# Will this change to a Trainium2 kernel pass its check?

The kernel runs 3 model parts in a row (ditl, mixerb, mamba370) on the 8 cores of one Trainium2 chip. It is written with Tile and Bass and kept as a source tree under src/, which a build step joins into one file. The check builds it, runs it in the instruction-level simulator with the race detector on, and compares the outputs with a reference. The source before the change passes.

## The change

~~~diff
--- a/src/common/setup.py
+++ b/src/common/setup.py
@@ -3,7 +3,7 @@
     ("one", [128, 128], F32), ("id32", [128, 128], F32), ("id", [128, 128], BF16), 
     ("ones", [128, 128], BF16), ("sel", [128, 48], BF16), ("fold32", [128, 32], F32),
     ("blk3", [128, 3, 32], F32), ("blk4", [128, 4, 32], F32), ("blkr", [128, 3, 32], F32), ("mhalf", [128, 4], F32),
-    ("zero", [128, 128], F32), ("mask32", [128, 128], F32), ("mask", [128, 128], BF16), ("junk", [128, 4], F32), ("epsr", [1, 132], F32),
+    ("zero", [128, 128], F32), ("mask32", [128, 128], F32), ("mask", [128, 128], BF16), ("junk", [128, 4], F32), ("heard", [128, 8, 4], F32), ("epsr", [1, 132], F32),
 ]
 def first(k, c):
     t, g, v, p0, d0 = k.t, k.pool, k.dve, c.pool, c.dve
--- a/src/ditl/attention.py
+++ b/src/ditl/attention.py
@@ -1,7 +1,7 @@
 from src.common import exchange
 from src.common.kit import ACT, ALU, AX, bf16, f32
-T_AT, A_AT = (1, 2, 4, 6), (3, 5, 7, 8)
-M_AT, C_AT, X_AT = (1, 2, 3, 4), (7, 8, 11, 12), (10, 14)
+T_AT, A_AT = (1, 2, 6, 8), (5, 7, 9, 10)
+M_AT, C_AT, X_AT = (1, 2, 3, 4), (5, 6, 11, 12), (10, 14)
 T_BANK = (4, 7)
 def scores(k, c, half):
     t, p = k.t, k.pe
@@ -15,7 +15,7 @@
     c.pe += 4
     c.scores = c.pe - 3
 def weigh(k, c, half, between, behind):
-    t, p, v, a0, d0 = k.t, k.pe, k.dve, c.act, c.dve
+    t, p, v, p0, a0, d0 = k.t, k.pe, k.dve, c.pe, c.act, c.dve
     g = lambda n: getattr(t, n + str(half))
     mx, sm, rc, mix, pr, pT = *(g(n) for n in ("mx", "sm", "rc", "mix")), t.pr, t.pT
     def maximum(u):
@@ -59,14 +59,15 @@
     for u in range(4):
         maximum(u)
         exponential(u)
-    c.act, c.dve = a0 + 4, d0 + 4
+    c.act = a0 + 4
+    behind(k, c)
+    transposed(0), transposed(1), copied(0), copied(1)
+    c.pe, c.dve = p0 + 2, d0 + 6
+    c.bank[0:4] = [(k.ACT, a0 + 1 + u) for u in range(4)]
     between(k, c)
-    behind(k, c)
-    p0 = c.pe
-    copied(0), copied(1), normalized(0), copied(2), copied(3), normalized(1)
-    transposed(0), transposed(1), result(0), transposed(2), result(1), transposed(3), result(2), result(3)
-    c.pe, c.dve = p0 + 8, d0 + 14
-    c.bank[0:4] = [(k.ACT, a0 + 1 + u) for u in range(4)]
+    normalized(0), copied(2), copied(3), normalized(1)
+    result(0), transposed(2), result(1), transposed(3), result(2), result(3)
+    c.pe, c.dve = p0 + 10, d0 + 14
     c.bank[4], c.bank[7], c.bank[6] = (k.DVE, d0 + C_AT[2]), (k.DVE, d0 + C_AT[3]), (k.DVE, d0 + 14)
 def prepare(k, c, half):
     t, p, v, a0, d0 = k.t, k.pe, k.dve, c.act, c.dve
--- a/src/ditl/qkv.py
+++ b/src/ditl/qkv.py
@@ -30,18 +30,20 @@
     c.kT = a0 + 1
     c.bank[K] = (k.ACT, a0 + 1)
     query_bias(k, c, 1, p0 + 2)
-def values(k, c):
+def values(k, c, tiles):
     t, p = k.t, k.pe
-    p.wait_ge(*c.bank[V])
-    wait(k, p, cfg.L_WV)
-    wait(k, p, cfg.L_VB)
-    for tt in range(4):
+    if 0 in tiles:
+        p.wait_ge(*c.bank[V])
+        wait(k, p, cfg.L_WV)
+        wait(k, p, cfg.L_VB)
+    for tt in tiles:
         out = f32(k, V)[:, tt * 128:tt * 128 + 128]
         p.matmul(out, lhsT=t.ones[0:1, :], rhs=t.bv[:], start=tt == 0, stop=False)
         for kk in range(8):
             mm = p.matmul(out, lhsT=t.hT[:, kk, tt * 128:tt * 128 + 128], rhs=t.wv[:, kk, :], start=False, stop=kk == 7 and tt == 3)
-    mm.then_inc(k.PE, 1)
-    c.pe = c.values = c.pe + 1
+    if 3 in tiles:
+        mm.then_inc(k.PE, 1)
+        c.pe = c.values = c.pe + 1
 def copy_values(k, c):
     t = k.t
     k.act.wait_ge(k.PE, c.values)
--- a/src/schedule.py
+++ b/src/schedule.py
@@ -1,4 +1,4 @@
-from src.common import setup, stream, warm
+from src.common import exchange, setup, stream, warm
 from src.common.arena import end_of
 from src.common.exchange import ARRIVED, LEFT
 from src.common.kit import ALU, start_counts
@@ -17,7 +17,7 @@
 R3 = (end_of(R2), dplan.RESULT + mplan.WEIGHTS + bplan.WEIGHTS)
 RB = (R2[0], bplan.ACTS)
 REGIONS = [RA, RL, RT, RO, RF, R0, R1, RM, R2, R3, RB]
-ARRIVALS = ["modA", "modB", "mix1a", "mix1b", "mix0a", "mix0b", "h21", "h20", "rs1a", "rs1b", "rs0a", "rs0b", "y01", "y00",
+ARRIVALS = ["first", "modA", "modB", "mix1a", "mix1b", "mix0a", "mix0b", "h21", "h20", "rs1a", "rs1b", "rs0a", "rs0b", "y01", "y00",
             "th0", "th1", "c0a", "c0b", "c1a", "c1b", "xn0", "xn1", "xT", "ba", "bb", "y2"]
 GATES = ["modA", "mix1b", "h21", "th0"]
 def all_loads(k, pid):
@@ -47,7 +47,7 @@
     load(mcfg.SECOND, len(bundles), "th0")
     mamba(k, c, x)
     e = k.pool
-    for n in ("y01", "y00", "xn1", "y2"):
+    for n in ("first", "y01", "y00", "xn1", "y2"):
         e.wait_ge(getattr(k.X, n), ARRIVED)
     e.wait_ge(k.sent, c.sent)
     e.wait_ge(k.DVE, c.dve)
@@ -61,6 +61,7 @@
 def ditl_front(k, c):
     t = k.t
     setup.first(k, c)
+    exchange.gather_slots(k, c, t.heard[:], t.mhalf[:], "first")
     setup.rest(k, c)
     mod.silu_cond(k, c)
     norm1.stats_on_act(k, c, 0)
@@ -73,28 +74,28 @@
     k.dve.wait_ge(k.DVE, c.dve)
     mod.send(k, c, t.mineA, t.mA, t.vcolA[:, dcfg.BMA:dcfg.BMA + 2], 4, at, "modA")
     norm1.scale(k, c, 0, g - 1, ALU.add)
-    warm.spin(k, c, 2, 7)
+    warm.spin(k, c, 1, 7)
     norm1.scale(k, c, 1, g)
-    warm.spin(k, c, 2, 7)
+    warm.spin(k, c, 1, 7)
     norm1.stats(k, c, 3)
     norm1.scale(k, c, 2, g + 1)
-    warm.spin(k, c, 3, 7)
     norm1.scale(k, c, 3, g + 2)
     mod.columns(k, c, dcfg.L_VB, t.vrowB[:], t.vcolB[:, 0:22], 5)
     c.vcolB = c.dve
     warm.spin(k, c, 2, 7)
     norm1.modulate(k, c)
     qkv.keys_and_queries(k, c)
+    qkv.values(k, c, (0,))
     attention.scores(k, c, 1)
-    qkv.values(k, c)
-    mod.product(k, c, t.wmB, 4, dcfg.L_WMB, 4)
-    c.mod_read = c.pe
+    qkv.values(k, c, (1, 2, 3))
     attention.weigh(k, c, 1, second_modulation, qkv.copy_values)
 def second_modulation(k, c):
     t = k.t
-    mod.columns(k, c, dcfg.L_WMB, t.vrowB2[:], t.vcolB[:, 22:26], 7)
+    mod.product(k, c, t.wmB, 4, dcfg.L_WMB, 0)
+    c.mod_read = c.pe
+    mod.columns(k, c, dcfg.L_WMB, t.vrowB2[:], t.vcolB[:, 22:26], 1)
     k.dve.wait_ge(k.DVE, c.dve)
-    mod.send(k, c, t.mineB, t.mB, t.vcolB[:, dcfg.BMB:dcfg.BMB + 4], 4, c.mod_read, "modB")
+    mod.send(k, c, t.mineB, t.mB, t.vcolB[:, dcfg.BMB:dcfg.BMB + 4], 0, c.mod_read, "modB")
 def ditl_back(k, c):
     bfold.constants(k, c)
     warm.spin(k, c, 2, 5)
~~~

## Review

The change adds a tile named heard and a gather named first, reorders attention.weigh, splits qkv.values and moves the second modulation product to bank 0. The question for this look: how does weigh in the unchanged src/ditl/attention.py set its waits, counts and banks?

~~~text
$ cat -n src/ditl/attention.py | sed -n '1,80p'
1	from src.common import exchange
2	from src.common.kit import ACT, ALU, AX, bf16, f32
3	T_AT, A_AT = (1, 2, 4, 6), (3, 5, 7, 8)
4	M_AT, C_AT, X_AT = (1, 2, 3, 4), (7, 8, 11, 12), (10, 14)
5	T_BANK = (4, 7)
6	def scores(k, c, half):
7	    t, p = k.t, k.pe
8	    p.wait_ge(k.ACT, c.kT)
9	    p.wait_ge(k.DVE, c.qT)
10	    for u in range(4):
11	        i, hs = u // 2, slice(u % 2 * 64, u % 2 * 64 + 64)
12	        q0 = half * 256 + i * 128
13	        p.wait_ge(*c.bank[u])
14	        p.matmul(f32(k, u), lhsT=t.qT[hs, q0:q0 + 128], rhs=t.kT[hs, :], start=True, stop=True).then_inc(k.PE, 1)
15	    c.pe += 4
16	    c.scores = c.pe - 3
17	def weigh(k, c, half, between, behind):
18	    t, p, v, a0, d0 = k.t, k.pe, k.dve, c.act, c.dve
19	    g = lambda n: getattr(t, n + str(half))
20	    mx, sm, rc, mix, pr, pT = *(g(n) for n in ("mx", "sm", "rc", "mix")), t.pr, t.pT
21	    def maximum(u):
22	        v.wait_ge(k.PE, c.scores + u)
23	        v.tensor_reduce(mx[:, u:u + 1], f32(k, u), AX.X, ALU.max, negate=True).then_inc(k.DVE, 1)
24	    def exponential(u):
25	        k.act.wait_ge(k.DVE, d0 + M_AT[u])
26	        k.act.activation(pr[:, u, :], f32(k, u), ACT.Exp, bias=mx[:, u:u + 1], accum_out=sm[:, u:u + 1]).then_inc(k.ACT, 1)
27	    def transposed(u):
28	        p.wait_ge(k.ACT, a0 + 1 + u)
29	        p.wait_ge(*(c.bank[T_BANK[u]] if u < 2 else (k.DVE, d0 + C_AT[u - 2])))
30	        for kt in range(4):
31	            mm = p.transpose(bf16(k, T_BANK[u % 2])[:, kt * 128:kt * 128 + 128], pr[:, u, kt * 128:kt * 128 + 128], t.id[:])
32	        mm.then_inc(k.PE, 1)
33	    def copied(u):
34	        v.wait_ge(k.PE, p0 + T_AT[u])
35	        if u >= 2:
36	            v.wait_ge(k.PE, p0 + A_AT[u - 2])
37	        v.tensor_copy(pT[:, 0, u % 2].rearrange("p t c -> p (t c)"), bf16(k, T_BANK[u % 2], 512)).then_inc(k.DVE, 1)
38	    def result(u):
39	        if u == 0:
40	            p.wait_ge(k.ACT, c.val)
41	            p.wait_ge(*c.bank[6])
42	        p.wait_ge(k.DVE, d0 + C_AT[u])
43	        if u == 2:
44	            p.wait_ge(k.DVE, d0 + X_AT[0])
45	        hs = slice(u % 2 * 64, u % 2 * 64 + 64)
46	        for kt in range(4):
47	            mm = p.matmul(f32(k, 6)[:, u * 64:u * 64 + 64], lhsT=pT[:, 0, u % 2, kt, :], rhs=t.val[:, kt, hs], start=kt == 0, stop=kt == 3)
48	        mm.then_inc(k.PE, 1)
49	    def normalized(i):
50	        s = slice(2 * i, 2 * i + 2)
51	        v.wait_ge(k.ACT, a0 + 2 * i + 2)
52	        v.reciprocal(rc[:, s], sm[:, s]).then_inc(k.DVE, 1)
53	        v.wait_ge(k.DVE, d0 + X_AT[i] - 1)
54	        v.wait_ge(k.PE, p0 + A_AT[2 * i + 1])
55	        v.tensor_tensor(mix[:, i, :].rearrange("p (h e) -> p h e", h=2), f32(k, 6)[:, i * 128:i * 128 + 128].rearrange("p (h e) -> p h e", h=2),
56	                        rc[:, s].unsqueeze(2).to_broadcast([128, 2, 64]), ALU.mult).then_inc(k.DVE, 1)
57	        k.pool.wait_ge(k.DVE, d0 + X_AT[i])
58	        exchange.scatter_tile(k, c, g("mixR")[:, i, :], mix[:, i, :], f"mix{half}{'ab'[i]}")
59	    for u in range(4):
60	        maximum(u)
61	        exponential(u)
62	    c.act, c.dve = a0 + 4, d0 + 4
63	    between(k, c)
64	    behind(k, c)
65	    p0 = c.pe
66	    copied(0), copied(1), normalized(0), copied(2), copied(3), normalized(1)
67	    transposed(0), transposed(1), result(0), transposed(2), result(1), transposed(3), result(2), result(3)
68	    c.pe, c.dve = p0 + 8, d0 + 14
69	    c.bank[0:4] = [(k.ACT, a0 + 1 + u) for u in range(4)]
70	    c.bank[4], c.bank[7], c.bank[6] = (k.DVE, d0 + C_AT[2]), (k.DVE, d0 + C_AT[3]), (k.DVE, d0 + 14)
71	def prepare(k, c, half):
72	    t, p, v, a0, d0 = k.t, k.pe, k.dve, c.act, c.dve
73	    mx, sm = getattr(t, f"mx{half}"), getattr(t, f"sm{half}")
74	    k.pe.wait_ge(k.ACT, c.qT0)
75	    scores(k, c, half)
76	    for u in range(4):
77	        v.wait_ge(k.PE, c.scores + u)
78	        v.tensor_reduce(mx[:, u:u + 1], f32(k, u), AX.X, ALU.max, negate=True).then_inc(k.DVE, 1)
79	        k.act.wait_ge(k.DVE, d0 + 1 + u)
80	        k.act.activation(t.pr[:, u, :], f32(k, u), ACT.Exp, bias=mx[:, u:u + 1], accum_out=sm[:, u:u + 1]).then_inc(k.ACT, 1)
~~~

Weigh hard-codes counts: the patched tables leave two PE and two DVE increments for the between callback, and c.bank[0:4] is now set before it. Candidate hazards: counts, banks 0, 1 and V, queue order. The question for this look: in which order does src/schedule.py emit the front and the back?

~~~text
$ cat -n src/schedule.py | sed -n '1,80p'
1	from src.common import setup, stream, warm
2	from src.common.arena import end_of
3	from src.common.exchange import ARRIVED, LEFT
4	from src.common.kit import ALU, start_counts
5	from src.ditl import attention, config as dcfg, finish, mlp, modulation as mod, norm1, norm2, oproj, plan as dplan, qkv
6	from src.mamba370 import config as bcfg, conv, decay, fold as bfold, gate, link, mix, out as bout, plan as bplan, rms
7	from src.mixerb import channel_mlp, channel_norm, config as mcfg, fold as mfold, plan as mplan, token_mix, token_norm
8	RA = (0, dplan.MODULATION)
9	RL = (0, bplan.LATE)
10	RT = (6144, mplan.ROWS)
11	RO = (end_of(RA), dplan.OUT)
12	RF = (RO[0], bplan.FADES)
13	R0 = (end_of(RO), setup.REGION + dplan.WEIGHTS + dplan.SMALL)
14	R1 = (end_of(R0), dplan.EARLY)
15	RM = (end_of(R0), mplan.ACTS)
16	R2 = (max(end_of(R1), end_of(RM)), dplan.of_half(1) + dplan.of_half(0))
17	R3 = (end_of(R2), dplan.RESULT + mplan.WEIGHTS + bplan.WEIGHTS)
18	RB = (R2[0], bplan.ACTS)
19	REGIONS = [RA, RL, RT, RO, RF, R0, R1, RM, R2, R3, RB]
20	ARRIVALS = ["modA", "modB", "mix1a", "mix1b", "mix0a", "mix0b", "h21", "h20", "rs1a", "rs1b", "rs0a", "rs0b", "y01", "y00",
21	            "th0", "th1", "c0a", "c0b", "c1a", "c1b", "xn0", "xn1", "xT", "ba", "bb", "y2"]
22	GATES = ["modA", "mix1b", "h21", "th0"]
23	def all_loads(k, pid):
24	    block0, block1 = mcfg.loads(k)
25	    return dcfg.loads(k, pid) + block0 + bcfg.loads(k, pid) + block1
26	def emit(k):
27	    c = start_counts(k)
28	    c.wcu = [0, 0]
29	    t = k.t
30	    static = all_loads(k, 0)
31	    k.at = stream.table([len(b) for b in static])
32	    stream.issue(k, k.act, static, 0, dcfg.ON_ACT)
33	    pid = k.sp.partition_id()
34	    bundles = all_loads(k, pid)
35	    def load(first, last, behind):
36	        k.sp.wait_ge(getattr(k.L, behind), LEFT)
37	        stream.issue(k, k.sp, bundles, first, last)
38	    stream.issue(k, k.sp, bundles, dcfg.L_WMA, dcfg.L_WV)
39	    ditl_front(k, c)
40	    k.sp.wait_ge(k.DVE, c.ident)
41	    load(dcfg.L_WV, dcfg.L_WUP, "modA")
42	    load(dcfg.L_WUP, dcfg.END, "mix1b")
43	    ditl_back(k, c)
44	    k.sp.wait_ge(k.PE, c.mod_read)
45	    load(mcfg.FIRST, mcfg.SECOND, "h21")
46	    x = mixer(k, c)
47	    load(mcfg.SECOND, len(bundles), "th0")
48	    mamba(k, c, x)
49	    e = k.pool
50	    for n in ("y01", "y00", "xn1", "y2"):
51	        e.wait_ge(getattr(k.X, n), ARRIVED)
52	    e.wait_ge(k.sent, c.sent)
53	    e.wait_ge(k.DVE, c.dve)
54	    e.wait_ge(k.ACT, c.act)
55	    e.wait_ge(k.PE, c.pe)
56	    e.nop().then_inc(k.end, 1)
57	    stored = {"y0f1": "y01", "y0f0": "y00", "y1f": "xn1", "y2f": "y2"}
58	    done = {(getattr(k.X, x), ARRIVED): [getattr(t, n)[:]] for n, x in stored.items()}
59	    done[(k.end, 1)] = [getattr(t, n)[:] for n in vars(t) if n not in stored] + [k.banks[:]]
60	    return done
61	def ditl_front(k, c):
62	    t = k.t
63	    setup.first(k, c)
64	    setup.rest(k, c)
65	    mod.silu_cond(k, c)
66	    norm1.stats_on_act(k, c, 0)
67	    norm1.stats(k, c, 1)
68	    g = c.pool
69	    norm1.stats(k, c, 2)
70	    mod.product(k, c, t.wmA, 2, dcfg.L_WMA, 4)
71	    at = c.pe
72	    mod.columns(k, c, dcfg.L_WMA, t.vrowA2[:], t.vcolA[:, 8:10], 5)
73	    k.dve.wait_ge(k.DVE, c.dve)
74	    mod.send(k, c, t.mineA, t.mA, t.vcolA[:, dcfg.BMA:dcfg.BMA + 2], 4, at, "modA")
75	    norm1.scale(k, c, 0, g - 1, ALU.add)
76	    warm.spin(k, c, 2, 7)
77	    norm1.scale(k, c, 1, g)
78	    warm.spin(k, c, 2, 7)
79	    norm1.stats(k, c, 3)
80	    norm1.scale(k, c, 2, g + 1)
~~~

Schedule.py captures g from c.pool at line 68 after setup, and places R0 with setup.REGION behind RO, so heard moves later tiles. The question: what do setup.first, setup.rest and REGION allocate, fill and increment?

~~~text
$ cat -n src/common/setup.py | sed -n '1,60p'
1	from src.common.kit import ALU, AX, BF16, F32
2	REGION = [
3	    ("one", [128, 128], F32), ("id32", [128, 128], F32), ("id", [128, 128], BF16), 
4	    ("ones", [128, 128], BF16), ("sel", [128, 48], BF16), ("fold32", [128, 32], F32),
5	    ("blk3", [128, 3, 32], F32), ("blk4", [128, 4, 32], F32), ("blkr", [128, 3, 32], F32), ("mhalf", [128, 4], F32),
6	    ("zero", [128, 128], F32), ("mask32", [128, 128], F32), ("mask", [128, 128], BF16), ("junk", [128, 4], F32), ("epsr", [1, 132], F32),
7	]
8	def first(k, c):
9	    t, g, v, p0, d0 = k.t, k.pool, k.dve, c.pool, c.dve
10	    g.memset(t.one[:], 1.0).then_inc(k.POOL, 1)
11	    g.wait_ge(k.POOL, p0 + 1)
12	    g.affine_select(t.id32[:], t.one[:], [[-1, 128]], ALU.is_equal, 0.0, base=0, channel_multiplier=1).then_inc(k.POOL, 1)
13	    g.memset(t.mhalf[:], -0.5).then_inc(k.POOL, 1)
14	    g.memset(t.zero[:], 0.0).then_inc(k.POOL, 1)
15	    g.wait_ge(k.POOL, p0 + 4)
16	    g.tensor_tensor(t.junk[:], t.one[:, :4], t.mhalf[:], ALU.pow).then_inc(k.POOL, 1)
17	    g.affine_select(t.mask32[:], t.zero[:], [[1, 128]], ALU.is_ge, -32768.0, base=0, channel_multiplier=-1).then_inc(k.POOL, 1)
18	    c.pool = c.masked32 = p0 + 6
19	    v.memset(t.ones[:], 1.0).then_inc(k.DVE, 1)
20	    v.wait_ge(k.POOL, p0 + 2)
21	    v.tensor_copy(t.id[:], t.id32[:]).then_inc(k.DVE, 1)
22	    c.dve = c.ident = d0 + 2
23	def rest(k, c):
24	    t, v, d0 = k.t, k.dve, c.dve
25	    v.memset(t.sel[:], 0.0).then_inc(k.DVE, 1)
26	    v.tensor_reduce(t.fold32[:], t.id32[:].rearrange("p (q b) -> p b q", b=32), AX.X, ALU.add).then_inc(k.DVE, 1)
27	    v.memset(t.epsr[:, 0:128], 1.0).then_inc(k.DVE, 1)
28	    for n, value in enumerate((0.0, 1e-6, 0.0)):
29	        v.memset(t.epsr[:, 128 + n:129 + n], value).then_inc(k.DVE, 1)
30	    v.wait_ge(k.DVE, d0 + 2)
31	    v.tensor_tensor(t.sel[:, 16:32], t.fold32[:, 0:16], t.fold32[:, 16:32], ALU.add).then_inc(k.DVE, 1)
32	    rows = t.fold32[:].unsqueeze(1)
33	    v.tensor_scalar(t.blk3[:], rows.to_broadcast([128, 3, 32]), 1.0 / 768, None, ALU.mult).then_inc(k.DVE, 1)
34	    v.tensor_scalar(t.blk4[:], rows.to_broadcast([128, 4, 32]), 1.0 / 1024, None, ALU.mult).then_inc(k.DVE, 1)
35	    v.tensor_scalar(t.blkr[:], rows.to_broadcast([128, 3, 32]), 1.0 / 1024, None, ALU.mult).then_inc(k.DVE, 1)
36	    v.wait_ge(k.DVE, d0 + 10)
37	    v.tensor_scalar(t.blkr[0:32], t.blkr[0:32], 2.0, None, ALU.mult).then_inc(k.DVE, 1)
38	    v.wait_ge(k.POOL, c.masked32)
39	    v.tensor_copy(t.mask[:], t.mask32[:]).then_inc(k.DVE, 1)
40	    c.dve = c.consts = d0 + 12
41	    v.memset(t.pick[:], 0.0).then_inc(k.DVE, 1)
42	    c.dve = c.blank = c.dve + 1
~~~

The diff puts heard's gather between setup.first and setup.rest, on a new arrival name. The question for this look: which engine, counts and semaphores does gather_slots in src/common/exchange.py use?

~~~text
$ cat -n src/common/exchange.py | sed -n '1,80p'
1	ARRIVED = LEFT = 16
2	ROWS = "R (S a) c -> S (R a) c"
3	SPREAD = "R (m a) c -> S (R a) m c"
4	SLOTS = "R p m -> S p R m"
5	def send(k, c, out, src, name, **pattern):
6	    local = getattr(k.L, name, None)
7	    c.sent += 16 * (local is None)
8	    k.pool.remote_dma_broadcast_einops(out, src, remote_sem=getattr(k.X, name), local_sem=local or k.sent, **pattern)
9	def scatter_tile(k, c, out, src, name):
10	    send(k, c, out, src, name, rearrange=ROWS)
11	def spread_rows(k, c, out, src, name):
12	    send(k, c, out, src, name, repeat=SPREAD, sizes={"a": 16})
13	def gather_slots(k, c, out, src, name):
14	    send(k, c, out, src, name, repeat=SLOTS)
~~~

Exchange.py counts a send without a local gate on k.sent and raises c.sent by 16. The diff shows mod.product, mod.columns and mod.send as the calls that change bank from 4, 7 and 4 to 0, 1 and 0. The question: which counts, banks and tiles does each of the three functions wait on and set?

~~~text
$ cat -n src/ditl/modulation.py | sed -n '1,70p'
1	from src.common import exchange
2	from src.common.kit import ACT, ALU, bf16, f32
3	from src.common.stream import wait
4	from src.ditl import config as cfg
5	def silu_cond(k, c):
6	    t, p0, a0, d0 = k.t, c.pe, c.act, c.dve
7	    wait(k, k.pe, cfg.L_COND)
8	    k.pe.wait_ge(k.DVE, c.ident)
9	    k.pe.transpose(bf16(k, 5, 8), t.vrowA[:], t.id[:8, :8]).then_inc(k.PE, 1)
10	    k.dve.wait_ge(k.PE, p0 + 1)
11	    k.dve.tensor_copy(t.vcolA[:, 0:8], bf16(k, 5, 8)).then_inc(k.DVE, 1)
12	    cond = t.vcolA[:, cfg.COND:cfg.COND + 8]
13	    k.act.wait_ge(k.DVE, d0 + 1)
14	    k.act.activation(t.sg[:], cond, ACT.Tanh, scale=0.5).then_inc(k.ACT, 1)
15	    k.dve.wait_ge(k.ACT, a0 + 1)
16	    k.dve.tensor_scalar(t.sg[:], t.sg[:], 0.5, 0.5, ALU.mult, ALU.add).then_inc(k.DVE, 1)
17	    k.dve.wait_ge(k.DVE, d0 + 2)
18	    k.dve.tensor_tensor(t.sc[:], t.sg[:], cond, ALU.mult).then_inc(k.DVE, 1)
19	    c.pe, c.act, c.dve = p0 + 1, a0 + 1, d0 + 3
20	    c.sc = d0 + 3
21	    c.bank[5] = (k.DVE, d0 + 1)
22	def columns(k, c, load, src, dst, bank):
23	    n = src.shape[0]
24	    wait(k, k.pe, load)
25	    k.pe.wait_ge(*c.bank[bank])
26	    k.pe.transpose(bf16(k, bank, n), src, k.t.id[:n, :n]).then_inc(k.PE, 1)
27	    k.dve.wait_ge(k.PE, c.pe + 1)
28	    k.dve.tensor_copy(dst, bf16(k, bank, n)).then_inc(k.DVE, 1)
29	    c.pe, c.dve = c.pe + 1, c.dve + 1
30	    c.bank[bank] = (k.DVE, c.dve)
31	def product(k, c, w, n, load, bank):
32	    wait(k, k.pe, load)
33	    k.pe.wait_ge(k.DVE, c.sc)
34	    k.pe.wait_ge(*c.bank[bank])
35	    for m in range(n):
36	        for kk in range(8):
37	            mm = k.pe.matmul(f32(k, bank)[:, m:m + 1], lhsT=w[:, kk, m * 128:m * 128 + 128], rhs=k.t.sc[:, kk:kk + 1], start=kk == 0, stop=kk == 7)
38	    mm.then_inc(k.PE, 1)
39	    c.pe += 1
40	def send(k, c, mine, every, bias, bank, at, name):
41	    n = mine.shape[1]
42	    k.dve.wait_ge(k.PE, at)
43	    k.dve.tensor_tensor(mine[:], f32(k, bank, n), bias, ALU.add).then_inc(k.DVE, 1)
44	    c.dve += 1
45	    c.bank[bank] = (k.DVE, c.dve)
46	    k.pool.wait_ge(k.DVE, c.dve)
47	    exchange.gather_slots(k, c, every[:], mine[:], name)
48	GATE1, GATE1_BIAS, SCALE2, SHIFT2, GATE2, GATE2_BIAS = range(6)
49	def gathered(k, c):
50	    t, v, d0 = k.t, k.dve, c.dve
51	    mB = t.mB[:].rearrange("p r n -> p (r n)")
52	    at = lambda j: mB[:, j:j + 8]
53	    v.wait_ge(k.X.modB, exchange.ARRIVED)
54	    v.wait_ge(k.DVE, c.vcolB)
55	    v.tensor_copy(t.mcols[:, GATE1, :], at(cfg.GATE1)).then_inc(k.DVE, 1)
56	    v.tensor_tensor(t.mcols[:, GATE1_BIAS, :], at(cfg.GATE1), t.vcolB[:, cfg.BO:cfg.BO + 8], ALU.mult).then_inc(k.DVE, 1)
57	    v.tensor_scalar(t.mcols[:, SCALE2, :], at(cfg.SCALE2), 1.0, None, ALU.add).then_inc(k.DVE, 1)
58	    v.tensor_copy(t.mcols[:, SHIFT2, :], at(cfg.SHIFT2)).then_inc(k.DVE, 1)
59	    v.tensor_copy(t.mcols[:, GATE2, :], at(cfg.GATE2)).then_inc(k.DVE, 1)
60	    v.tensor_tensor(t.mcols[:, GATE2_BIAS, :], at(cfg.GATE2), t.vcolB[:, cfg.BDN:cfg.BDN + 8], ALU.mult).then_inc(k.DVE, 1)
61	    v.wait_ge(k.DVE, d0 + 6)
62	    v.tensor_copy(t.mhl[:, 0], t.mcols[:]).then_inc(k.DVE, 1)
63	    v.wait_ge(k.DVE, d0 + 7)
64	    v.tensor_tensor(t.mhl[:, 1], t.mcols[:], t.mhl[:, 0], ALU.subtract).then_inc(k.DVE, 1)
65	    c.dve = c.mcols = d0 + 8
66	def along_rows(k, c, first, bank):
67	    t = k.t
68	    k.pe.wait_ge(k.DVE, c.mcols)
69	    k.pe.wait_ge(*c.bank[bank])
70	    for n in range(2):
~~~

Modulation.product and columns give one PE increment each, columns and send one DVE increment each, which fits the two tables. The diff splits qkv.values into tile 0 before the scores and tiles 1 to 3 after them. The question for this look: what are the V bank, its waits, its bias rows and copy_values in the unchanged src/ditl/qkv.py?

~~~text
$ cat -n src/ditl/qkv.py | sed -n '1,70p'
1	from src.common.kit import ACT, ALU, f32
2	from src.common.stream import wait
3	from src.ditl import config as cfg
4	K, V, Q = 4, 5, 6
5	def query_bias(k, c, half, at):
6	    t = k.t
7	    k.dve.wait_ge(k.PE, at)
8	    k.dve.wait_ge(k.DVE, c.vcolB)
9	    k.dve.tensor_scalar(t.qT[:, half * 256:half * 256 + 256], f32(k, Q, 256), t.vcolB[:, cfg.BQ:cfg.BQ + 1], 0.125, ALU.add, ALU.mult).then_inc(k.DVE, 1)
10	    k.dve.tensor_scalar(t.bq8[:], t.vcolB[:, cfg.BQ:cfg.BQ + 1], 0.125, None, ALU.mult).then_inc(k.DVE, 1)
11	    c.qT, c.bq8 = c.dve + 1, c.dve + 2
12	    c.dve += 2
13	    c.bank[Q] = (k.DVE, c.qT)
14	def keys_and_queries(k, c):
15	    t, p, p0, a0 = k.t, k.pe, c.pe, c.act
16	    p.wait_ge(*c.bank[K])
17	    p.wait_ge(*c.bank[Q])
18	    wait(k, p, cfg.L_WK)
19	    wait(k, p, cfg.L_WQ)
20	    for kk in range(8):
21	        p.wait_ge(k.DVE, c.hT + kk)
22	        mk = p.matmul(f32(k, K), lhsT=t.wk[:, kk, :], rhs=t.hT[:, kk, :], start=kk == 0, stop=kk == 7)
23	        mq = p.matmul(f32(k, Q, 256), lhsT=t.wq[:, kk, :], rhs=t.hT[:, kk, 256:512], start=kk == 0, stop=kk == 7)
24	    mk.then_inc(k.PE, 1)
25	    mq.then_inc(k.PE, 1)
26	    k.act.wait_ge(k.PE, p0 + 1)
27	    k.act.wait_ge(k.DVE, c.vcolB)
28	    k.act.activation(t.kT[:], f32(k, K), ACT.Identity, bias=t.vcolB[:, cfg.BK:cfg.BK + 1]).then_inc(k.ACT, 1)
29	    c.pe, c.act = p0 + 2, a0 + 1
30	    c.kT = a0 + 1
31	    c.bank[K] = (k.ACT, a0 + 1)
32	    query_bias(k, c, 1, p0 + 2)
33	def values(k, c):
34	    t, p = k.t, k.pe
35	    p.wait_ge(*c.bank[V])
36	    wait(k, p, cfg.L_WV)
37	    wait(k, p, cfg.L_VB)
38	    for tt in range(4):
39	        out = f32(k, V)[:, tt * 128:tt * 128 + 128]
40	        p.matmul(out, lhsT=t.ones[0:1, :], rhs=t.bv[:], start=tt == 0, stop=False)
41	        for kk in range(8):
42	            mm = p.matmul(out, lhsT=t.hT[:, kk, tt * 128:tt * 128 + 128], rhs=t.wv[:, kk, :], start=False, stop=kk == 7 and tt == 3)
43	    mm.then_inc(k.PE, 1)
44	    c.pe = c.values = c.pe + 1
45	def copy_values(k, c):
46	    t = k.t
47	    k.act.wait_ge(k.PE, c.values)
48	    k.act.copy(t.val[:].rearrange("p t c -> p (t c)"), f32(k, V)).then_inc(k.ACT, 1)
49	    c.act = c.val = c.act + 1
50	    c.bank[V] = (k.ACT, c.act)
51	def queries(k, c):
52	    t, p = k.t, k.pe
53	    p.wait_ge(*c.bank[Q])
54	    for kk in range(8):
55	        mm = p.matmul(f32(k, Q, 256), lhsT=t.wq[:, kk, :], rhs=t.hT[:, kk, 0:256], start=kk == 0, stop=kk == 7)
56	    mm.then_inc(k.PE, 1)
57	    c.pe += 1
58	    k.act.wait_ge(k.PE, c.pe)
59	    k.act.wait_ge(k.DVE, c.bq8)
60	    k.act.activation(t.qT[:, 0:256], f32(k, Q, 256), ACT.Identity, bias=t.bq8[:], scale=0.125).then_inc(k.ACT, 1)
61	    c.act = c.qT0 = c.act + 1
62	    c.bank[Q] = (k.ACT, c.act)
~~~

Qkv.py shows bank V as 5, with copy_values waiting for c.values. Tile 0 of values now opens bank 5 before the score starts in banks 0 to 3. Schedule.py takes end_of from src/common/arena.py and lists RL at 0 and RT at 6144 beside RA, RO and R0. The question: how does the arena place tiles, and does it check limits or overlaps?

~~~text
$ cat -n src/common/arena.py | sed -n '1,60p'
1	from contextlib import contextmanager
2	from types import SimpleNamespace
3	from concourse import mybir
4	from src.common.kit import F32
5	ORIGIN, LIMIT = 16512, 229344
6	SIZE = {"float32": 4, "bfloat16": 2}
7	def width(shape, dtype):
8	    n = SIZE[str(dtype).split(".")[-1]]
9	    for d in shape[1:]:
10	        n *= d
11	    return -(-n // 32) * 32
12	def end_of(region):
13	    base, items = region
14	    return base + sum(width(s, d) for _, s, d in items)
15	def lay(nc, t, region):
16	    at, items = region
17	    for name, shape, dtype in items:
18	        assert not hasattr(t, name), name
19	        assert ORIGIN + at + width(shape, dtype) <= LIMIT, name
20	        setattr(t, name, nc.alloc_sbuf_tensor_at(name, list(shape), dtype, offset=ORIGIN + at))
21	        at += width(shape, dtype)
22	@contextmanager
23	def open_arena(nc, regions):
24	    with nc.sbuf_tensor("arena", [128, LIMIT - ORIGIN - 64], mybir.dt.uint8) as _, nc.psum_tensor("banks", [128, 8, 512], F32) as banks:
25	        t = SimpleNamespace()
26	        for r in regions:
27	            lay(nc, t, r)
28	        yield t, banks
~~~

Arena.py asserts each tile ends at or below LIMIT 229344 from ORIGIN 16512. The question for this look: what do src/ditl/plan.py's lists put into R0, RO, RA, R1 and R2, so that the sizes around heard can be added?

~~~text
$ cat -n src/ditl/plan.py | sed -n '1,70p'
1	from src.common.kit import BF16, F32
2	MODULATION = [("wmA", [128, 8, 256], BF16), ("wmB", [128, 8, 512], BF16)]
3	WEIGHTS = [
4	    ("wq", [128, 8, 128], BF16), ("wk", [128, 8, 128], BF16),
5	    ("wv", [128, 8, 128], BF16), ("wup", [128, 8, 512], BF16), ("wdn", [128, 4, 1024], BF16),
6	]
7	OUT = [("wo", [128, 8, 1024], BF16)]
8	EARLY = [("x", [128, 4, 1024], BF16), ("xh", [128, 4, 1024], BF16), ("hT", [128, 8, 512], BF16)]
9	SMALL = [
10	    ("vrowA", [8, 128], BF16), ("vrowA2", [2, 128], BF16), ("vrowB", [22, 128], BF16), ("vrowB2", [4, 128], BF16), ("bv", [1, 128], BF16), ("vcolA", [128, 10], F32), ("vcolB", [128, 26], F32),
11	    ("sg", [128, 8], F32), ("sc", [128, 8], BF16), ("mineA", [128, 2], F32), ("mA", [128, 8, 2], F32), ("mineB", [128, 4], F32), ("mB", [128, 8, 4], F32),
12	    ("g1", [128, 8], F32), ("st", [128, 4, 2, 6], F32), ("mv", [128, 4, 2], F32), ("ve", [128, 4], F32), ("rs", [128, 4], F32),
13	    ("mcols", [128, 6, 8], F32), ("mhl", [128, 2, 6, 8], BF16), ("mrows", [128, 6, 256], F32), ("pick", [128, 48], BF16),
14	    ("bq8", [128, 1], F32), ("qT", [128, 512], BF16), ("kT", [128, 512], BF16), ("val", [128, 4, 128], BF16),
15	    ("pr", [128, 4, 512], BF16), ("pT", [128, 2, 2, 4, 128], BF16),
16	]
17	def of_half(h):
18	    return [(n + str(h), s, d) for n, s, d in (
19	        ("mx", [128, 4], F32), ("sm", [128, 4], F32), ("rc", [128, 4], F32), ("mix", [128, 2, 128], BF16), ("mixR", [128, 2, 128], BF16),
20	        ("mixT", [128, 8, 32], BF16), ("xb", [128, 256], F32), ("x1", [128, 256], F32), ("xb2", [128, 256], F32), ("nss", [128, 3], F32), ("nsq", [128, 256], BF16),
21	        ("nvar", [128, 1], F32), ("nrs", [128, 1], F32), ("h2c", [128, 256], F32), ("h2n", [128, 256], BF16), ("h2T", [128, 8, 32], BF16),
22	        ("h2", [128, 8, 256], BF16), ("hid", [128, 4, 2, 128], BF16), ("part", [128, 2, 1024], BF16), ("recv", [128, 2, 1024], BF16),
23	        ("x2", [128, 256], F32), ("y0", [128, 256], BF16), ("yss", [128, 3], F32))]
24	RESULT = [("y0f1", [128, 8, 256], BF16), ("y0f0", [128, 8, 256], BF16)]
~~~

In the ditl plan wmA and wmB fill RA. The question: what are the sizes of WEIGHTS and ACTS that stack behind R0 in src/mixerb/plan.py?

~~~text
$ cat -n src/mixerb/plan.py | sed -n '1,14p'
1	from src.common.kit import BF16, F32
2	def of_block(b):
3	    return [(n + str(b), s, d) for n, s, d in (
4	        ("wtu", [128, 2, 384], BF16), ("wtd", [128, 3, 256], BF16), ("wcu", [128, 6, 384], BF16), ("wcd", [128, 3, 768], BF16),
5	        ("bcd", [1, 768], BF16), ("bcb", [128, 6], BF16), ("bupf", [128, 3], F32),
6	        ("tvar", [96, 1], F32), ("trs", [96, 1], F32), ("cst", [128, 2, 3, 6], F32),
7	        ("cmv", [128, 2, 2], F32), ("cve", [128, 2], F32), ("crs", [128, 2], F32), ("xn", [96, 256], BF16), ("xss", [96, 3], F32))]
8	WEIGHTS = of_block(0) + of_block(1) + [("vrowM", [40, 128], BF16), ("vcolM", [128, 40], F32), ("tgb", [96, 4, 256], BF16)]
9	ROWS = [("trow", [1, 4, 768], BF16)]
10	ACTS = [
11	    ("tsq", [96, 256], BF16), ("tmid", [96, 256], F32), ("th", [96, 256], BF16), ("hA", [128, 6, 256], BF16), ("xA", [128, 6, 256], BF16), ("tg", [128, 3, 768], BF16), ("x1b", [128, 2, 768], BF16),
12	    ("cxh", [128, 2, 768], BF16), ("chT", [128, 6, 2, 128], BF16), ("chid", [128, 2, 3, 128], BF16), ("cpart", [128, 2, 768], BF16), ("crecv", [128, 2, 768], BF16),
13	    ("y1f", [128, 6, 256], BF16),
14	]
~~~

The mixerb plan is one part of the stacking behind R0. The question: what sizes do ACTS, WEIGHTS, LATE and FADES have in src/mamba370/plan.py?

~~~text
$ cat -n src/mamba370/plan.py | sed -n '1,18p'
1	from src.common.kit import BF16, F32
2	from src.mamba370.config import WIDTH
3	WEIGHTS = [
4	    ("vrowS", [26, 128], BF16), ("vcolS", [128, 26], F32), ("wb", [128, 8, WIDTH], BF16),
5	    ("hb", [128, 3, 4], BF16), ("hbf", [128, 2, 4], F32), ("na", [128, 4], F32), ("skf", [128, 2], F32), ("dsk", [128, 2, 128], BF16),
6	    ("tri", [128, 256], BF16), ("uT", [128, 4, 260], BF16),
7	]
8	LATE = [("wo2", [128, 2, 1024], BF16), ("diag", [128, 4, 4, 128], BF16)]
9	FADES = [("D", [128, 4, 384], BF16), ("sg2", [128, 6, 256], F32), ("sT", [128, 4, 256], BF16), ("link", [128, 4, 384], BF16)]
10	ARRIVING = [("xT", [128, 8, 192], BF16), ("brecv", [128, 2, 1026], BF16), ("y2f", [128, 8, 256], BF16)]
11	ACTS = ARRIVING + [
12	    ("ysq1", [96, 256], BF16), ("yms", [96, 1], F32), ("yrs", [96, 1], F32), ("yxh", [96, 256], BF16), ("yxs", [128, 192], BF16),
13	    ("dT", [4, 256], F32), ("dz", [128, 2, 4], F32), ("da", [128, 2, 4], F32), ("dt", [128, 2, 4], F32), ("dth", [128, 2, 4], F32), ("aa", [128, 2, 4], F32),
14	    ("ahi", [128, 2, 4], BF16), ("alo", [128, 2, 4], BF16), ("nrun", [128, 2, 4], F32), 
15	    ("Gm", [128, 384], BF16), ("vdt", [128, 2, 4, 64], BF16), ("gz", [128, 2, 256], BF16),
16	    ("yT", [128, 2, 256], BF16), ("ysq", [128, 2, 256], BF16), ("bpart", [128, 2, 1026], BF16), ("yr", [128, 256], BF16),
17	    ("bs2", [128, 4], F32), ("bro", [128, 1], F32), ("y2", [128, 256], BF16),
18	]
~~~

Exchange.send passes source, target and both semaphores to remote_dma_broadcast_einops, and first now runs it earliest in the front. The question: how does src/common/kit.py allocate the arrival and gate semaphores, and what do f32 and bf16 map to?

~~~text
$ cat -n src/common/kit.py | sed -n '1,21p'
1	from types import SimpleNamespace
2	from concourse import mybir
3	F32, BF16 = mybir.dt.float32, mybir.dt.bfloat16
4	ALU, ACT, AX = mybir.AluOpType, mybir.ActivationFunctionType, mybir.AxisListType
5	HALVES = (1, 0)
6	def open_kit(tc, ins, t, banks, arrivals, gates):
7	    nc = tc.nc
8	    k = SimpleNamespace(tc=tc, nc=nc, ins=ins, t=t, banks=banks, pe=nc.tensor, act=nc.scalar, dve=nc.vector, pool=nc.gpsimd, sp=nc.sync)
9	    for n in ("PE", "ACT", "DVE", "POOL"):
10	        setattr(k, n, tc.alloc_semaphore("count_" + n.lower()))
11	    k.X = SimpleNamespace(**{n: tc.alloc_semaphore("x_" + n, fresh=True) for n in arrivals})
12	    k.L = SimpleNamespace(**{n: tc.alloc_semaphore("l_" + n) for n in gates})
13	    return k
14	def start_counts(k):
15	    return SimpleNamespace(pe=0, act=0, dve=0, pool=0, sent=0, bank=[(k.PE, 0)] * 8, rs=[0] * 8)
16	def f32(k, b, n=512, p=128):
17	    return k.banks[:p, b, :n]
18	def bf16(k, b, n=1024, p=128):
19	    return k.banks[:p, b, :].bitcast(BF16)[:, :n]
20	def wide(k, b, n):
21	    return k.banks[:, b:b + 2, :].rearrange("p b c -> p (b c)")[:, :n]
~~~

The x_ semaphores are allocated with fresh=True. The plans give every size behind R0 except wb, whose width is WIDTH, and R3's end decides whether the 128 bytes of heard fit below LIMIT 229344. The question: what is WIDTH in src/mamba370/config.py?

~~~text
$ cat -n src/mamba370/config.py | sed -n '1,23p'
1	import concourse.bass as bass
2	from src.ditl.config import chunks, rows
3	from src.mixerb import config as before
4	EPS = 1e-5
5	VAL, PUT, GET = (0, 1), 2, 3
6	ZCOL, DTCOL, WIDTH = 512, 768, 772
7	GA, GO, TAP = 0, 8, 10
8	L_VEC, L_W, L_WO = before.BREAK, before.BREAK + 1, before.BREAK + 2
9	def loads(k, pid):
10	    t, g = k.t, lambda n: k.ins["mamba370_" + n]
11	    vec = [(t.vrowS[GA:GA + 8, :], rows(g("g_a"))), (t.vrowS[GO:GO + 2, :], rows(g("g_o")))]
12	    taps = g("taps")
13	    vec.append((t.vrowS[TAP:TAP + 8, :], taps[:, bass.ds(pid * 256, 256)].rearrange("j (n p) -> j n p", p=128)))
14	    vec.append((t.vrowS[TAP + 8:TAP + 16, :], taps[:, 2048:2304].rearrange("j (n p) -> j n p", p=128)))
15	    for n, name in enumerate(("dt_bias", "a_log", "skip")):
16	        vec.append((t.hb[:, n, :], g(name)[0:4].unsqueeze(0).to_broadcast([128, 4])))
17	    u = chunks(g("w_u"))
18	    return [
19	        vec,
20	        [(t.wb[:, :, 0:256], u[:, :, bass.ds(pid * 256, 256)]), (t.wb[:, :, 256:512], u[:, :, 2048:2304]),
21	         (t.wb[:, :, ZCOL:ZCOL + 256], chunks(g("w_z"))), (t.wb[:, :, DTCOL:WIDTH], chunks(g("w_dt")))],
22	        [(t.wo2[:], chunks(g("w_o")))],
23	    ]
~~~

WIDTH is 772. The question: does the changed kernel pass?

## Verdict

1. The change adds heard and the send first, splits values around scores, moves the product of the second modulation into weigh, and puts the second modulation on banks 0 and 1.
2. Counts: product and columns add two PE increments, columns and send two DVE increments. After two transposes and two copies, the results and later transposes get PE 5 to 10 and the DVE ends at 14, as T_AT, A_AT, C_AT and X_AT say.
3. Cycle: result(1) needs copy 6, normalized(0) needs PE 7, and transposed(2) and (3) need copies 5 and 6 issued before them; no cycle. The loads from L_WV up to L_WUP wait on L.modA, sent earlier.
4. Banks: c.bank[0:4] holds the exponentials before product and columns wait on it; columns and send then record DVE counts. Transposed(1) waits c.bank[7]. Bank 5 is not used by scores.
5. Memory: heard takes 128 bytes in R0. The regions behind it start from end_of(R0) and shift alike, and RL and RT stay inside RA. R3 ends at 211712, below 229344 - 16512 = 212832. mod_read still guards wmA and wmB.
6. Send first: the Pool waits for p0+4, after the memset of mhalf. k.sent and X.first are waited at the end. x_first is a fresh semaphore. A limit on early sends stays open, judged small because modA makes the same call.
7. The sums weigh most and agree: passes.

Forecast: passes.

## The check

~~~text
tile_stack_ditl_mixerb_mamba370.py: 37 modules, 1710 lines
Relative error of output 0 in the simulator: 2.310e-03
Relative error of output 1 in the simulator: 5.169e-03
Relative error of output 2 in the simulator: 6.834e-03
1 passed
~~~

## What the pass rests on

The check passed with three small relative errors, so the counts held in that run. The table entry A_AT[3] is now 10, because product and columns add two PE increments inside weigh, and normalized(1) is its reader in the printed code. The question: does the kernel fail when this entry alone goes back to its old value 8?

The count A_AT[3] = 10 makes the DVE multiply of normalized(1) wait for result(3), the last PE increment of weigh, before it reads columns 128 to 255 of PSUM bank 6. The two PE increments of product and columns now fall after p0 and before result(3), so the old value 8 stands for transposed(3). With 8 the multiply can be released before result(2) and result(3), which write those columns, and no later wait of the DVE in weigh covers them.

~~~diff
--- a/src/ditl/attention.py
+++ b/src/ditl/attention.py
@@ -1,6 +1,6 @@
 from src.common import exchange
 from src.common.kit import ACT, ALU, AX, bf16, f32
-T_AT, A_AT = (1, 2, 6, 8), (5, 7, 9, 10)
+T_AT, A_AT = (1, 2, 6, 8), (5, 7, 9, 8)
 M_AT, C_AT, X_AT = (1, 2, 3, 4), (5, 6, 11, 12), (10, 14)
 T_BANK = (4, 7)
 def scores(k, c, half):
~~~

Data race: the race detector likely stops the run with a RaceCondition between the DVE read of PSUM bank 6 in normalized(1) and the PE matmuls of result(2) or result(3).

~~~text
tile_stack_ditl_mixerb_mamba370.py: 37 modules, 1710 lines
E   concourse.bass_interp.WorkerRaceCondition: Worker process crashed during simulation: 1 (exit code 1), 2 (exit code 1), 3 (exit code 1), 4 (exit code 1), 5 (exit code 1), 6 (exit code 1), 7 (exit code 1), 8 (exit code 1)
E   Worker 1 raised bass_rust.PsumBankConflict: PSUM bank conflict (core 0): DVE READ(banks) and the earlier PE WRITE(banks) both use PSUM bank 6, partitions 0-31, and nothing orders them: the earlier instruction is PE instruction #176 and engine DVE is only synchronized with PE instructions through #168. Two engines may not access one 2048-byte PSUM bank within the same 32-partition quadrant at the same time, reads included and whether or not their bytes overlap (here partitions 0-127 on PE and 0-127 on DVE): the bank is one single-ported RAM per partition and the hardware does not arbitrate. On trn2 the NEFF runs to completion and NRT reports TRAINIUM_NC_ERROR_TYPE_PSUM_COLLISION (NRT_EXEC_COMPLETED_WITH_ERR, code 1004), a colliding read can return corrupted data and a colliding Activation or DVE write is mostly dropped; measured for every pairing of a PE write, an Activation read or write and a DVE read or write in one block, clean across quadrants and across banks. Order the two with a semaphore wait, or put them on different banks. (neuron-cc's scheduler fences such pairs, in a 
E   Prior Instruction I-713 :  PE Matmult out=[dt.float32@banks_set+3264:[[4096, 128], [1, 64]]] in=[dt.bfloat16@timed_kernel/val_150_set+448:[[512, 128], [1, 64]], dt.bfloat16@timed_kernel/pT_152_set+896:[[2048, 128], [1, 128]]] start_tensor_calc=False stop_tensor_calc=True tile_size=(128, 128) tile_position=(0, 0)  update:S[count_pe]++1 layer=timed_kernel
E   Current Instruction I-676 : DVE TensorTensor wait:S[count_pe]>=23 out=[dt.bfloat16@timed_kernel/mix1_172_set+128:[[256, 128], [1, 128]]] in=[dt.float32@banks_set+3200:[[4096, 128], [1, 128]], dt.float32@timed_kernel/rc1_171_set+2:[[4, 128], [1, 2], [0, 64]]] op=AluOpType.mult  update:S[count_dve]++1 layer=timed_kernel
E   Prior WRITE AP: PhysicalAccessPattern(ap=[[4096, 128], [1, 64]], offset=3264, dtype=dt.float32, dynamic_ap_info=None, memref='banks', memsetref='banks_set', shape_register=None, bass_ap=None)
E   Current READ AP: PhysicalAccessPattern(ap=[[4096, 128], [1, 128]], offset=3200, dtype=dt.float32, dynamic_ap_info=None, memref='banks', memsetref='banks_set', shape_register=None, bass_ap=None)
E   Prior Instruction Traceback:
E     File "test_sim_stack_ditl_mixerb_mamba370.py", line 1161, in test_tile_stack_ditl_mixerb_mamba370
E       _rtest()
E     File "test_sim_stack_ditl_mixerb_mamba370.py", line 867, in test_tile_stack_ditl_mixerb_mamba370
E       _ret = tile_stack_ditl_mixerb_mamba370_kernel(tc, ins, outs)
E     File "src/main.py:28, in tile_stack_ditl_mixerb_mamba370_kernel
E       done.update(schedule__emit(k))
E     File "src/schedule.py:39, in schedule__emit
E       schedule__ditl_front(k, c)
E     File "src/schedule.py:91, in schedule__ditl_front
E       ditl_attention__weigh(k, c, 1, schedule__second_modulation, ditl_qkv__copy_values)
E     File "src/ditl/attention.py:69, in ditl_attention__weigh
E       result(0), transposed(2), result(1), transposed(3), result(2), result(3)
E     File "src/ditl/attention.py:47, in result
E       mm = p.matmul(common_kit__f32(k, 6)[:, u * 64:u * 64 + 64], lhsT=pT[:, 0, u % 2, kt, :], rhs=t.val[:, kt, hs], start=kt == 0, stop=kt == 3)
E   Current Instruction Traceback:
E     File "test_sim_stack_ditl_mixerb_mamba370.py", line 1161, in test_tile_stack_ditl_mixerb_mamba370
E       _rtest()
E     File "test_sim_stack_ditl_mixerb_mamba370.py", line 867, in test_tile_stack_ditl_mixerb_mamba370
E       _ret = tile_stack_ditl_mixerb_mamba370_kernel(tc, ins, outs)
E     File "src/main.py:28, in tile_stack_ditl_mixerb_mamba370_kernel
E       done.update(schedule__emit(k))
E     File "src/schedule.py:39, in schedule__emit
E       schedule__ditl_front(k, c)
E     File "src/schedule.py:91, in schedule__ditl_front
E       ditl_attention__weigh(k, c, 1, schedule__second_modulation, ditl_qkv__copy_values)
E     File "src/ditl/attention.py:68, in ditl_attention__weigh
E       normalized(0), copied(2), copied(3), normalized(1)
E     File "src/ditl/attention.py:55, in normalized
E       v.tensor_tensor(mix[:, i, :].rearrange("p (h e) -> p h e", h=2), common_kit__f32(k, 6)[:, i * 128:i * 128 + 128].rearrange("p (h e) -> p h e", h=2),
E   (The other workers' errors are in this exception's `raised`, and on stderr.)
1 failed
~~~

## Why

In src/ditl/attention.py the changed `weigh` takes `p0` at its start, and its callback `second_modulation` is emitted after the first two transposes. `mod.product` and `mod.columns` there each raise `count_pe` by one, so, counted from `p0`, `transposed(3)` is increment 8 and `result(3)` increment 10, the value that `A_AT[3]` now has. `normalized(1)` waits for that count before its DVE multiply reads PSUM bank 6. With 8 alone put back, the multiply waited for `count_pe` 23, and worker 1 raised a `PsumBankConflict`: nothing ordered this read and the write of `result(3)`. That run isolates this entry; no run isolates the other counts, the bank moves or `heard`.

In the two versions that passed, `A_AT[3]` equalled the number of PE increments from `p0` through `result(3)`, 8 and then 10; the version with 8 and ten increments failed.

Read before the verdict: src/ditl/attention.py:1-80, src/schedule.py:1-80, src/common/setup.py:1-60, src/common/exchange.py:1-80, src/ditl/modulation.py:1-70, src/ditl/qkv.py:1-70, src/common/arena.py:1-60, src/ditl/plan.py:1-70, src/mixerb/plan.py:1-14, src/mamba370/plan.py:1-18, src/common/kit.py:1-21, src/mamba370/config.py:1-23.
